# Will this change to a Trainium2 kernel pass its check?

The kernel runs 3 model parts in a row (pe, gru, lumina) on the 8 cores of one Trainium2 chip. It is written with Tile and Bass and kept as a source tree under src/, which a build step joins into one file. The check builds it, runs it in the instruction-level simulator with the race detector on, and compares the outputs with a reference. The source before the change passes.

## The change

~~~diff
--- a/src/common/banks.py
+++ b/src/common/banks.py
@@ -22,7 +22,8 @@
     ("gate_h", (4,), "gru", "gru", ()),
     ("state", (5, 6), "down", "gru", ()),
     ("warm_gru", (7,), "gru", "gru", ()),
-    ("late", (1, 3), "gru", "gru_out", ("gate_rx", "gate_z")),
+    ("shift", (7, 3), "gru", "gru", ("gate_z", "warm_gru")),
+    ("late", (1, 3), "gru", "gru_out", ("gate_rx", "gate_z", "shift")),
     ("norm_x", (0, 2), "gru_out", "l_in", ()),
     ("rows1_late", (5,), "gru_out", "l_in", ()),
     ("angles", (7,), "l_in", "l_in", ()),
--- a/src/common/consts.py
+++ b/src/common/consts.py
@@ -6,6 +6,7 @@
     ("k_minus", 1024, (P, P), BF, "start", "end"),
     ("k_neghalf", 3200, (P, 1), F32, "start", "end"),
     ("k_eps", 3232, (P, 2), F32, "start", "end"),
+    ("k_32th", 3968, (P, 1), BF, "start", "end"),
 )
 EPS_COLS = (1e-5, 1e-6)
 def tables():
@@ -23,6 +24,7 @@
     batch.load(nc.scalar, sb.k_mats[:, :, :].rearrange("p a b -> p (a b)"), packed[:, :])
     batch.load(nc.scalar, sb.k_minus[:, :], minus[:, :])
     nc.gpsimd.memset(sb.k_neghalf[:, :], -0.5)
+    nc.gpsimd.memset(sb.k_32th[:, :], 1 / 32)
     for i, eps in enumerate(EPS_COLS):
         inst = nc.gpsimd.memset(sb.k_eps[:, i : i + 1], eps)
     k.pool.chain(inst)
--- a/src/gru/layer.py
+++ b/src/gru/layer.py
@@ -19,9 +19,13 @@
         if c == 0:
             state.first(self.k, self.g, self.small, self.blank)
         self.last = mark
-def run(k, entry, start):
+def run(k, entry, start, fold):
     g, late = entry.g, output.Output(k, 2, 1, banks.of("late"))
-    steps.run(k, g, entry.last, {0: start, steps.STEPS - 1: late.seed})
+    def seed():
+        k.pe.after(k.act, fold.rows)
+        late.seed()
+    fills = {s: fold.scale for s in range(1, 5)} | {5: fold.keep_shift}
+    steps.run(k, g, entry.last, {0: start, 4: fold.shift, 5: seed}, fills)
     tables.use(k, tables.ATTENTION)
     return g, late
 def early_rows(k, g):
--- a/src/gru/plan.py
+++ b/src/gru/plan.py
@@ -21,6 +21,6 @@
     ("g_n", A0 + 27392, (P, 192), F32, "gru", "gru"),
     ("g_t", A0 + 28160, (P, 192), F32, "gru", "gru"),
     ("g_y1", W_DN + 16384, (P, 2, 768), BF, "gru", "l_wo"),
-    ("g_yT", W_DN + 19456, (P, 6, 64), BF, "gru", "l_wo"),
+    ("g_yT", A0 + 17664, (P, 6, 64), BF, "gru", "l_wo"),
 )
 
--- a/src/gru/steps.py
+++ b/src/gru/steps.py
@@ -41,7 +41,7 @@
     for call in pieces[KC + 1 :]:
         call()
     return [*marks, of_state(k, g, s, "z", z, False)]
-def gates(k, g, s, marks):
+def gates(k, g, s, marks, fill):
     nc, sb = k.nc, k.sb
     rx, z, h = sb.bank(BANKS_RX[s // 2 % 2]), sb.bank(BANKS_Z[s // 2 % 2]), sb.bank(BANK_H)
     k.act.after(k.pe, marks[0])
@@ -50,6 +50,7 @@
     k.dve.after(k.pe, marks[1])
     k.dve.chain(nc.vector.tensor_mul(sb.g_t[:, :], sb.g_r[:, :], h[:, 0:EACH]))
     g.added[s] = k.dve.mark(nc.vector.tensor_add(sb.g_t[:, :], sb.g_t[:, :], rx[:, EACH : 2 * EACH]))
+    fill()
     k.act.after(k.pe, marks[2])
     k.act.after(k.dve, g.read.get(s - 1))
     sig_z = k.act.mark(nc.scalar.activation(out=sb.g_z[:, :], in_=z[:, 0:EACH], func=ACT.Sigmoid))
@@ -60,21 +61,21 @@
     zh = k.dve.mark(state.old(k, sb.g_zhb[:, :]))
     k.dve.after(k.act, tanh)
     return zh, k.dve.mark(state.minus_new(k, sb.g_nub[:, :]))
-def run(k, g, y_last, calls):
+def run(k, g, y_last, calls, fills):
     sb = k.sb
     for i in range(2):
         k.stream.wait(k.pe, f"g_w_in{i}")
     k.pe.after(k.dve, y_last)
     pieces = []
     for s in range(STEPS):
-        zh, new = gates(k, g, s, products(k, g, s))
+        zh, new = gates(k, g, s, products(k, g, s), fills.get(s, lambda: None))
         if s % 2 == 0 and s + 2 < STEPS:
             pieces = pair_pieces(k, s // 2 + 1)
         ahead, behind = FILL[s % 2]
         for call in pieces[:ahead]:
             call()
-        if not pieces:
-            warm(k, BANK_SPARE, 3 if s + 1 < STEPS else 2)
+        if s + 1 == STEPS:
+            warm(k, BANK_SPARE, 2)
         if s in calls:
             calls[s]()
         state.turn(k, g, s + 1, zh, new, lambda: state.old(k, sb.g_zh[:, :]))
--- a/src/lumina/config.py
+++ b/src/lumina/config.py
@@ -8,6 +8,5 @@
 EPS = 1e-6
 SCALE = 0.125
 GRU_WIDTH = 768
-ORDER = tuple(range(12))
 SHIFT_A, GAIN_A, GATE_A, SHIFT_M, GAIN_M, GATE_M = range(6)
 
--- a/src/lumina/enter.py
+++ b/src/lumina/enter.py
@@ -1,8 +1,8 @@
 from src.common import banks, consts, norm, rope
 from src.common.lines import Batch
 from src.common.names import ACT, ALU, P
-from src.lumina import load, mod
-from src.lumina.config import EPS, GRU_WIDTH, ORDER, OWN, SHIFT_A, XC
+from src.lumina import load
+from src.lumina.config import EPS, GRU_WIDTH, OWN, XC
 BANK_ANGLES, BANKS_NORM = banks.of("angles"), banks.of("norm_x")
 def norm_and_send(k, g, late):
     nc, sb = k.nc, k.sb
@@ -39,17 +39,8 @@
     return angles.copied
 def blank(k):
     nc, sb = k.nc, k.sb
-    nc.vector.memset(sb.l_qa[64:128, :, :], 0.0)
-    nc.vector.memset(sb.l_ka[64:128, :, :], 1.0)
-    return k.dve.mark(nc.vector.memset(sb.l_va[:, :, :, :], 1.0))
-def spread(k, gains):
-    sb, marks = k.sb, []
-    k.act.after(k.dve, gains)
-    k.dve.after(k.dve, gains)
-    for i, c in enumerate(ORDER):
-        dst = sb.l_hT[:, c].rearrange("p (r t) -> p r t", t=32)
-        line = (k.dve, k.act, k.dve)[i % 3]
-        k.x.arrived(line, "nall")
-        marks.append((line, norm.affine(k, line, dst, sb.l_nall[:, :, c % XC], sb.l_g1[:, c : c + 1], mod.vector(k, SHIFT_A, c))))
-    return marks
+    k.pool.after(k.pe, k.down_done)
+    nc.gpsimd.memset(sb.l_qa[64:128, :, :], 0.0)
+    k.pool.chain(nc.gpsimd.memset(sb.l_ka[64:128, :, :], 1.0))
+    return k.pool.mark(nc.gpsimd.memset(sb.l_va[:, :, :, :], 1.0))
 
--- /dev/null
+++ b/src/lumina/fold.py
@@ -0,0 +1,51 @@
+from src.common import banks
+from src.common.names import ACT, ALU, P
+from src.lumina.config import KC, SHIFT_A, XC
+BANKS_SHIFT = banks.of("shift")
+PARTS = ((0, 384), (384, 192))
+class Fold:
+    def __init__(self, k):
+        self.k, self.scaled, self.folded, self.rows = k, [], [], 0
+        sb = k.sb
+        self.first = (sb.l_f0, sb.l_f1, sb.l_f2, sb.l_f3, sb.l_f4, sb.l_f5)
+    def ready(self, line):
+        for i in range(5):
+            self.k.stream.wait(line, f"l_qkv{i}")
+        line.after(self.k.dve, self.k.gains)
+    def scale(self):
+        k, c = self.k, len(self.scaled)
+        self.ready(k.act)
+        inst = k.nc.scalar.activation(out=self.first[c][:, :], in_=k.sb.l_w_qkv[:, c], func=ACT.Copy, scale=k.sb.l_g1[:, c : c + 1])
+        self.scaled.append(k.act.mark(inst))
+    def shift(self):
+        k, sb = self.k, self.k.sb
+        self.ready(k.pe)
+        for c in range(KC):
+            j = c % 4
+            lhs = sb.l_sh[:, c : c + 1].broadcast_to([P, 32])
+            for bank, (at, n) in zip(BANKS_SHIFT, PARTS):
+                out = sb.bank(bank)[32 * j : 32 * j + 32, 0:n]
+                inst = k.nc.tensor.matmul(out, lhsT=lhs, rhs=sb.l_w_qkv[:, c, at : at + n], start=c < 4, stop=c >= KC - 4, skip_group_check=True)
+        self.shifted = k.pe.mark(inst)
+    def keep_shift(self):
+        k = self.k
+        k.act.after(k.pe, self.shifted)
+        for bank, (at, n) in zip(BANKS_SHIFT, PARTS):
+            self.rows = k.act.mark(k.nc.scalar.copy(k.sb.l_brow[:, at : at + n], k.sb.bank(bank)[:, 0:n]))
+    def weights(self):
+        k, sb = self.k, self.k.sb
+        k.dve.after(k.pe, self.shifted)
+        for c in range(XC):
+            k.dve.after(k.act, self.scaled[c])
+            w = sb.l_w_qkv
+            inst = k.nc.vector.scalar_tensor_tensor(
+                out=w[:, c], in0=w[:, c + XC], scalar=sb.l_g1[:, c + XC : c + XC + 1], in1=self.first[c][:, :], op0=ALU.mult, op1=ALU.add
+            )
+            self.folded.append(k.dve.mark(inst))
+    def seed(self, out, at, n, turned):
+        k, sb = self.k, self.k.sb
+        k.pe.after(k.act, self.rows)
+        rows, by = sb.l_brow[:, at : at + n], sb.k_32th[:, :].broadcast_to([P, out.shape[1] if turned else P])
+        lhs, rhs = (rows, by) if turned else (by, rows)
+        k.nc.tensor.matmul(out, lhsT=lhs, rhs=rhs, start=True, stop=False, skip_group_check=True)
+
--- a/src/lumina/layer.py
+++ b/src/lumina/layer.py
@@ -1,4 +1,4 @@
-from src.lumina import attention, enter, load, mod, output, project
+from src.lumina import attention, enter, load, output, project
 def prefetch_early(k):
     for key, out, in_ in load.projection_weights(k):
         k.stream.push(key, out, in_, [(k.pe, k.up_done[7])])
@@ -10,8 +10,8 @@
         self.batch, self.mark = enter.load_angles(k), None
     def make(self, k):
         self.mark = enter.tables(k, self.batch)
-def project_heads(k, angles, ones):
-    return project.run(k, enter.spread(k, mod.gains(k)), angles, ones)
+def project_heads(k, fold, angles, ones):
+    return project.run(k, fold, angles, ones)
 def weigh_heads(k, turns, v):
     output.partials(k, attention.run(k, turns, v))
 def middle(k, x):
--- a/src/lumina/mod.py
+++ b/src/lumina/mod.py
@@ -1,6 +1,6 @@
 from src.common import banks, vectors
 from src.common.names import ACT, P
-from src.lumina.config import GAIN_A, GAIN_M, KC
+from src.lumina.config import GAIN_A, GAIN_M, KC, SHIFT_A
 BANK = banks.of("mod")
 def vector(k, which, c=0, count=1):
     at = KC * which + c
@@ -39,6 +39,7 @@
 def gains(k):
     nc, sb = k.nc, k.sb
     k.x.arrived(k.dve, "mod")
+    nc.vector.tensor_copy(sb.l_sh[:, :], vector(k, SHIFT_A, 0, KC))
     nc.vector.tensor_scalar_add(sb.l_g1[:, :], vector(k, GAIN_A, 0, KC), 1.0)
     return k.dve.mark(nc.vector.tensor_scalar_add(sb.l_g2[:, :], vector(k, GAIN_M, 0, KC), 1.0))
 
--- a/src/lumina/plan.py
+++ b/src/lumina/plan.py
@@ -1,5 +1,5 @@
 from src.common.names import BF, F32, P
-from src.pe.plan import A0
+from src.pe.plan import A0, W_DN
 W0 = 68608
 V0 = 4096
 L0, L1 = A0, A0 + 29184 + 18048
@@ -24,7 +24,15 @@
     ("l_cx", L0 + 1920, (P, 6, 32), F32, "l_in", "l_in"),
     ("l_sqx", L0 + 2688, (P, 6, 32), BF, "l_in", "l_in"),
     ("l_rx", L0 + 3072, (P, 2, 32), F32, "l_in", "l_in"),
-    ("l_nall", L0 + 7680, (P, 8, 6, 32), BF, "up", "l_in"),
+    ("l_nall", L0 + 7680, (P, 8, 6, 32), BF, "up", "l_qkv"),
+    ("l_sh", 3936, (P, 12), BF, "start", "end"),
+    ("l_brow", W0 + 22272, (P, 576), BF, "gru", "l_qkv"),
+    ("l_f0", L0 + 5120, (P, 576), F32, "gru", "l_in"),
+    ("l_f1", L0 + 10752, (P, 576), F32, "gru", "l_in"),
+    ("l_f2", L0 + 13056, (P, 576), F32, "gru", "l_in"),
+    ("l_f3", L0 + 15360, (P, 576), F32, "gru", "l_in"),
+    ("l_f4", L0 + 52480, (P, 576), F32, "gru", "l_in"),
+    ("l_f5", W0 + 19968, (P, 576), F32, "gru", "l_in"),
     ("l_xT", L1, (P, 6, 32), BF, "l_in", "l_wo"),
     ("l_angx", W0 + 84480, (P, 8, 2, 32, 2), BF, "gru", "l_in"),
     ("l_angn", W0 + 86528, (P, 2, 2, 32), BF, "gru", "l_in"),
@@ -32,16 +40,15 @@
     ("l_sinT", W0 + 87296, (P, 256), BF, "gru", "l_qkv"),
     ("l_recv", V0, (P, 8, 384), BF, "l_in", "l_down"),
     ("l_h2all", V0 + 6144, (P, 8, 12, 32), BF, "l_in", "l_ff"),
-    ("l_hT", V0 + 12288, (P, 12, 256), BF, "l_in", "l_qkv"),
     ("l_sq", V0 + 18432, (P, 3, 256), BF, "l_qkv", "l_qkv"),
     ("l_rs", V0 + 19968, (P, 3, 256), F32, "l_qkv", "l_qkv"),
     ("l_ln", V0 + 23040, (P, 3, 256), F32, "l_qkv", "l_qkv"),
     ("l_qg", V0 + 26112, (P, 3, 256), BF, "l_qkv", "l_qkv"),
     ("l_t1", V0 + 27648, (P, 3, 256), BF, "l_qkv", "l_qkv"),
     ("l_t2", V0 + 29184, (P, 3, 256), BF, "l_qkv", "l_qkv"),
-    ("l_qa", V0 + 30720, (P, 3, 256), BF, "l_in", "l_att"),
-    ("l_ka", V0 + 32256, (P, 3, 256), BF, "l_in", "l_att"),
-    ("l_va", V0 + 33792, (P, 2, 3, 128), BF, "l_in", "l_att"),
+    ("l_qa", W_DN + 19456, (P, 3, 256), BF, "gru", "l_att"),
+    ("l_ka", W_DN + 20992, (P, 3, 256), BF, "gru", "l_att"),
+    ("l_va", W_DN + 22528, (P, 2, 3, 128), BF, "gru", "l_att"),
     ("l_PT", V0 + 35328, (P, 3, 2, 256), BF, "l_att", "l_att"),
     ("l_lnr", V0 + 38400, (P, 2, 256), F32, "l_att", "l_att"),
     ("l_rl", V0 + 40448, (P, 2, 256), F32, "l_att", "l_att"),
--- a/src/lumina/project.py
+++ b/src/lumina/project.py
@@ -1,8 +1,7 @@
 from src.common import banks, consts, norm, rope, vectors
 from src.common.names import ACT, ALU, P
-from src.lumina.config import EPS, KC, ORDER, TOKENS
+from src.lumina.config import EPS, TOKENS, XC
 BANKS, BANKS_MEAN, BANKS_V = banks.of("pack"), banks.of("mean"), banks.of("l_v")
-LOADS = (("l_qkv0",), ("l_qkv1",), ("l_qkv2", "l_qkv3"))
 def packs(sb):
     low, high = slice(0, 64), slice(64, 128)
     return (
@@ -10,14 +9,17 @@
         ("lumina_gk", [(low, sb.l_ka[0:64, 0]), (high, sb.l_ka[0:64, 1])]),
         ("lumina_gqk", [(low, sb.l_qa[0:64, 2]), (high, sb.l_ka[0:64, 2])]),
     )
-def product(k, i, h):
+def seed(k, fold):
+    for i in range(3):
+        fold.seed(k.sb.bank(BANKS[i])[:, 0:TOKENS], i * P, P, True)
+    for t in range(2):
+        fold.seed(k.sb.bank(BANKS_V[t])[:, 0:192], 384, 192, False)
+def product(k, i, fold):
     nc, sb = k.nc, k.sb
     ps = sb.bank(BANKS[i])[:, 0:TOKENS]
-    for key in LOADS[i]:
-        k.stream.wait(k.pe, key)
-    for j, c in enumerate(ORDER):
-        k.pe.after(*h[j])
-        inst = nc.tensor.matmul(ps, lhsT=sb.l_w_qkv[:, c, i * P : (i + 1) * P], rhs=sb.l_hT[:, c], start=(j == 0), stop=(j == KC - 1))
+    for c in range(XC):
+        k.pe.after(k.dve, fold.folded[c])
+        inst = nc.tensor.matmul(ps, lhsT=sb.l_w_qkv[:, c, i * P : (i + 1) * P], rhs=sb.l_nall[:, :, c], start=False, stop=(c == XC - 1), skip_group_check=True)
     raw = k.pe.mark(inst)
     k.act.after(k.pe, raw)
     return raw, k.act.mark(nc.scalar.activation(out=sb.l_sq[:, i], in_=ps, func=ACT.Square))
@@ -30,33 +32,36 @@
     k.dve.after(k.pe, raw)
     k.dve.after(k.act, m)
     return k.dve.mark(nc.vector.scalar_tensor_tensor(out=sb.l_qg[:, i], in0=sb.bank(BANKS[i])[:, 0:TOKENS], scalar=vectors.col(k, gain), in1=sb.l_rs[:, i], op0=ALU.mult, op1=ALU.mult))
-def values(k, t, h):
+def values(k, t):
     nc, sb = k.nc, k.sb
     ps = sb.bank(BANKS_V[t])[:, 0:192]
-    k.stream.wait(k.pe, "l_qkv4")
-    for c in range(KC):
-        inst = nc.tensor.matmul(ps, lhsT=sb.l_hT[:, c, t * P : (t + 1) * P], rhs=sb.l_w_qkv[:, c, 384:576], start=(c == 0), stop=(c == KC - 1))
+    for c in range(XC):
+        for i in range(4):
+            rows = ps[32 * i : 32 * i + 32]
+            inst = nc.tensor.matmul(rows, lhsT=sb.l_nall[:, 4 * t + i, c], rhs=sb.l_w_qkv[:, c, 384:576], start=False, stop=(c == XC - 1), skip_group_check=True)
     k.act.after(k.pe, k.pe.mark(inst))
     for head in range(3):
         at = 64 * (head % 2)
         inst = nc.scalar.copy(sb.l_va[:, t, head, at : at + 64], ps[:, 64 * head : 64 * head + 64])
     return k.act.mark(inst)
-def run(k, h, tables, ones):
+def run(k, fold, tables, ones):
     sb = k.sb
     raws, squares, turns = {}, {}, {}
     plan = packs(sb)
     k.pe.after(k.act, tables)
-    raws[0], squares[0] = product(k, 0, h)
-    raws[1], squares[1] = product(k, 1, h)
+    seed(k, fold)
+    k.x.arrived(k.pe, "nall")
+    raws[0], squares[0] = product(k, 0, fold)
+    raws[1], squares[1] = product(k, 1, fold)
     normed = {0: head_norm(k, 0, raws[0], squares[0], plan[0][0])}
-    raws[2], squares[2] = product(k, 2, h)
+    raws[2], squares[2] = product(k, 2, fold)
     normed[1] = head_norm(k, 1, raws[1], squares[1], plan[1][0])
-    k.act.after(k.dve, ones)
-    values(k, 0, h)
+    k.act.after(k.pool, ones)
+    values(k, 0)
     normed[2] = head_norm(k, 2, raws[2], squares[2], plan[2][0])
     for i in range(3):
         if i == 1:
-            v = values(k, 1, h)
+            v = values(k, 1)
         k.dve.after(k.act, tables)
         turns[i] = rope.rotate(k, sb.l_qg[:, i], (k.dve, normed[i]), TOKENS, sb.l_cosT[:, :], sb.l_sinT[:, :], BANKS[i], (k.dve, normed[i]), sb.l_t1[:, i], sb.l_t2[:, i], plan[i][1])
     return turns, v
--- a/src/main.py
+++ b/src/main.py
@@ -17,6 +17,7 @@
         self.pool, self.sp = Line(tc, nc.gpsimd, "pool"), Line(tc, nc.sync, "sp")
         self.stream, self.x = Stream(tc, self.sp), Exchange(tc, nc)
         self.up_done, self.wo_done, self.down_done, self.cols, self.mod, self.norms, self.send_free = {}, 0, 0, 0, 0, None, 0
+        self.gains = 0
         self.sb = Arena(tc.nc, [*consts.ROWS, *vectors.ROWS, *pe_plan.ROWS, *gru_plan.ROWS, *lumina_plan.ROWS])
         consts.name_matrices(self.sb)
 def input_shard_spec():
--- a/src/pe/layer.py
+++ b/src/pe/layer.py
@@ -60,6 +60,7 @@
         k.x.departed(line, k.x.sent)
     gru_layer.prefetch(k)
     lumina_layer.prefetch_early(k)
+    k.gains = mod.gains(k)
     entry = gru_layer.Entry(k, gru_layer.small_loads(k, [(k.pe, k.wo_done)]))
     return mlp.down(k, act, x2_mark, entry.chunk), entry
 
--- a/src/schedule.py
+++ b/src/schedule.py
@@ -5,7 +5,7 @@
 from src.common.warm import warm
 from src.gru import layer as gru
 from src.gru.output import rows as rows_of
-from src.lumina import enter, plan
+from src.lumina import enter, fold, plan
 from src.lumina import layer as lumina
 from src.lumina import mlp as mlp_of_lumina
 from src.pe import layer as pe
@@ -18,10 +18,12 @@
     y0, y1, y2 = Rows(k, "y0", 160, 1024), Rows(k, "y1", 96, 768), Rows(k, "y2", 32, 1536)
     with passage(k, "trunk", plan.trunk_use(sb.rows), (), (y0, y1)):
         y, entry = pe.run(k)
-        angles = lumina.Angles(k)
-        g, late = gru.run(k, entry, lambda: lumina.prefetch_late(k))
+        angles, ones, folded = lumina.Angles(k), enter.blank(k), fold.Fold(k)
+        g, late = gru.run(k, entry, lambda: lumina.prefetch_late(k), folded)
         x = enter.norm_and_send(k, g, late)
-        ones = enter.blank(k)
+        folded.scale()
+        folded.scale()
+        folded.weights()
         last = rows_of(k, sb.l_xT[:, :, :], (k.dve, x), banks.of("rows1_late"), sb.g_y1[:, 1], k.act)
         wide, narrow = mlp.rows(k, y)
         k.pe.after(k.dve, narrow)
@@ -29,7 +31,7 @@
         k.x.arrived(k.pool, "nall")
         y0.send(k, 0, 128, sb.pe_y0n[:, 0], (k.act, wide))
         y0.send(k, 128, 32, sb.pe_y0n[0:32, 1], (k.dve, narrow))
-        turns, v = lumina.project_heads(k, angles.mark, ones)
+        turns, v = lumina.project_heads(k, folded, angles.mark, ones)
         y1.send(k, 64, 32, sb.g_y1[0:32, 1], (k.act, last))
         y1.send(k, 0, 64, sb.g_y1[0:64, 0], gru.early_rows(k, g))
     with passage(k, "heads", plan.HEADS_USE):
~~~

## Review

The diff gives gates in src/gru/steps.py a fill argument and run a fills argument, hangs fold.shift on step 4 and a seed with a wait for fold.rows on step 5, and keeps the warm call for the last step alone. Which engine calls stand around fill() and calls[s] in each step, and which banks do the steps and the remaining warm call name?

~~~text
$ cat -n src/gru/steps.py | sed -n '1,80p'
1	from src.common import banks
2	from src.common.names import ACT
3	from src.common.warm import warm
4	from src.gru import state
5	from src.gru.config import EACH, FIRST_BLOCK, GROUPS, KC, SEQ, STEPS
6	BANKS_RX, BANKS_Z, BANK_H, BANK_SPARE = banks.of("gate_rx"), banks.of("gate_z"), banks.of("gate_h"), banks.of("warm_gru")
7	GATES = {"r": slice(0, 1), "z": slice(1, 2), "n": slice(2, 3), "r n": slice(0, 3, 2)}
8	FILL = ((5, 1), (7, 1))
9	class Steps:
10	    def __init__(self):
11	        self.heads, self.tails, self.state, self.read, self.added = {}, {}, {}, {}, {}
12	def by_gate(k, lhs, rows, gates, out, start, stop):
13	    cols = GATES[gates]
14	    n = EACH * len(range(3)[cols])
15	    gate = rows.rearrange("p (g n) -> p g n", g=3)
16	    for j in range(GROUPS):
17	        rhs = gate[:, cols, EACH * j : EACH * (j + 1)]
18	        inst = k.nc.tensor.matmul(out[32 * j : 32 * j + 32, 0:n], lhsT=lhs, rhs=rhs, start=start, stop=stop, skip_group_check=True)
19	    return inst
20	def input_pieces(k, pair, gates, out):
21	    sb, x0 = k.sb, SEQ * (FIRST_BLOCK + 2 * pair)
22	    calls = [lambda c=c: by_gate(k, sb.pe_y0[:, c, x0 : x0 + 2 * SEQ], sb.g_w_in[:, c], gates, out, c == 0, False) for c in range(KC)]
23	    return [*calls, lambda: by_gate(k, sb.k_ones[0:1, 0:32], sb.g_b_in[:, :], gates, out, False, True)]
24	def pair_pieces(k, pair):
25	    rx, z = input_pieces(k, pair, "r n", k.sb.bank(BANKS_RX[pair % 2])), input_pieces(k, pair, "z", k.sb.bank(BANKS_Z[pair % 2]))
26	    return [*rx, z[0], z[-1], *z[1:-1]]
27	def of_state(k, g, s, gate, out, start):
28	    for c in range(KC):
29	        k.pe.after(k.act if c < 4 else k.dve, (g.heads if c < 4 else g.tails)[s])
30	        inst = by_gate(k, k.sb.g_hT[:, c, s], k.sb.g_w_back[:, c], gate, out, start and c == 0, c == KC - 1)
31	    return k.pe.mark(inst)
32	def products(k, g, s):
33	    sb, pair = k.sb, s // 2
34	    rx, z, h = sb.bank(BANKS_RX[pair % 2]), sb.bank(BANKS_Z[pair % 2]), sb.bank(BANK_H)
35	    pieces = pair_pieces(k, 0) if s == 0 else []
36	    for call in pieces[: KC + 1]:
37	        call()
38	    for i in range(8):
39	        k.stream.wait(k.pe, f"g_w_back{i}")
40	    marks = [of_state(k, g, s, "r", rx, False), of_state(k, g, s, "n", h, s % 2 == 0)]
41	    for call in pieces[KC + 1 :]:
42	        call()
43	    return [*marks, of_state(k, g, s, "z", z, False)]
44	def gates(k, g, s, marks):
45	    nc, sb = k.nc, k.sb
46	    rx, z, h = sb.bank(BANKS_RX[s // 2 % 2]), sb.bank(BANKS_Z[s // 2 % 2]), sb.bank(BANK_H)
47	    k.act.after(k.pe, marks[0])
48	    sig_r = k.act.mark(nc.scalar.activation(out=sb.g_r[:, :], in_=rx[:, 0:EACH], func=ACT.Sigmoid))
49	    k.dve.after(k.act, sig_r)
50	    k.dve.after(k.pe, marks[1])
51	    k.dve.chain(nc.vector.tensor_mul(sb.g_t[:, :], sb.g_r[:, :], h[:, 0:EACH]))
52	    g.added[s] = k.dve.mark(nc.vector.tensor_add(sb.g_t[:, :], sb.g_t[:, :], rx[:, EACH : 2 * EACH]))
53	    k.act.after(k.pe, marks[2])
54	    k.act.after(k.dve, g.read.get(s - 1))
55	    sig_z = k.act.mark(nc.scalar.activation(out=sb.g_z[:, :], in_=z[:, 0:EACH], func=ACT.Sigmoid))
56	    k.act.after(k.dve, g.added[s])
57	    tanh = k.act.mark(nc.scalar.activation(out=sb.g_n[:, :], in_=sb.g_t[:, :], func=ACT.Tanh))
58	    k.dve.after(k.act, sig_z)
59	    k.dve.after(k.dve, g.state[s - 1])
60	    zh = k.dve.mark(state.old(k, sb.g_zhb[:, :]))
61	    k.dve.after(k.act, tanh)
62	    return zh, k.dve.mark(state.minus_new(k, sb.g_nub[:, :]))
63	def run(k, g, y_last, calls):
64	    sb = k.sb
65	    for i in range(2):
66	        k.stream.wait(k.pe, f"g_w_in{i}")
67	    k.pe.after(k.dve, y_last)
68	    pieces = []
69	    for s in range(STEPS):
70	        zh, new = gates(k, g, s, products(k, g, s))
71	        if s % 2 == 0 and s + 2 < STEPS:
72	            pieces = pair_pieces(k, s // 2 + 1)
73	        ahead, behind = FILL[s % 2]
74	        for call in pieces[:ahead]:
75	            call()
76	        if not pieces:
77	            warm(k, BANK_SPARE, 3 if s + 1 < STEPS else 2)
78	        if s in calls:
79	            calls[s]()
80	        state.turn(k, g, s + 1, zh, new, lambda: state.old(k, sb.g_zh[:, :]))
~~~

The steps show shift() running on the PE at the end of step 4 ahead of state.turn, and seed() at step 5; which banks gate_rx, gate_z and warm_gru hold was not among those lines. From banks.of and the diff hunk in src/common/banks.py: which bank numbers do shift, gate_z, warm_gru, late, down and up hold, and what does each row's last field check?

~~~text
$ cat -n src/common/banks.py | sed -n '1,75p'
1	from src.common.stages import STAGES
2	ROWS = (
3	    ("tile", (0, 1), "start", "qkv", ()),
4	    ("q", (2,), "start", "qkv", ()),
5	    ("k", (3,), "start", "qkv", ()),
6	    ("pair", (4, 5), "start", "qkv", ()),
7	    ("v", (6,), "start", "qkv", ()),
8	    ("spare", (7,), "start", "qkv", ()),
9	    ("max", (0, 1, 2, 3), "qkv", "att", ("tile", "q", "k")),
10	    ("score", (4, 5), "att", "att", ()),
11	    ("out", (6, 7), "att", "att", ()),
12	    ("own", (2, 3), "wo", "wo", ()),
13	    ("wo", (0, 1, 2, 3), "wo", "wo", ("own",)),
14	    ("norm", (4, 5), "wo", "wo", ()),
15	    ("mod", (7,), "wo", "up", ()),
16	    ("warm_wo", (6,), "wo", "wo", ()),
17	    ("up", (0, 1, 2, 3, 6, 7, 4, 5), "up", "up", ("mod",)),
18	    ("down", (0, 1, 2, 3), "down", "down", ()),
19	    ("rows0", (4, 7), "gru_out", "gru_out", ()),
20	    ("gate_rx", (0, 1), "gru", "gru", ()),
21	    ("gate_z", (2, 3), "gru", "gru", ()),
22	    ("gate_h", (4,), "gru", "gru", ()),
23	    ("state", (5, 6), "down", "gru", ()),
24	    ("warm_gru", (7,), "gru", "gru", ()),
25	    ("late", (1, 3), "gru", "gru_out", ("gate_rx", "gate_z")),
26	    ("norm_x", (0, 2), "gru_out", "l_in", ()),
27	    ("rows1_late", (5,), "gru_out", "l_in", ()),
28	    ("angles", (7,), "l_in", "l_in", ()),
29	    ("pack", (0, 1, 2), "l_qkv", "l_qkv", ()),
30	    ("mean", (3, 4, 5), "l_qkv", "l_qkv", ()),
31	    ("rows1_early", (3, 4), "l_qkv", "l_qkv", ("mean",)),
32	    ("l_v", (6, 7), "l_qkv", "l_qkv", ()),
33	    ("l_score", (0, 1, 2), "l_att", "l_att", ()),
34	    ("l_max", (3, 4, 5), "l_att", "l_att", ()),
35	    ("l_out", (3, 4, 5), "l_att", "l_att", ("l_max",)),
36	    ("l_row", (6, 7), "l_att", "l_att", ()),
37	    ("warm_att", (7,), "l_att", "l_att", ("l_row",)),
38	    ("part", (0, 1, 2, 6), "l_wo", "l_wo", ()),
39	    ("sum", (7, 0), "l_wo", "l_wo", ("part",)),
40	    ("l_norm", (3, 4), "l_wo", "l_wo", ()),
41	    ("warm_wo2", (5,), "l_wo", "l_wo", ()),
42	    ("gate", (0, 2), "l_ff", "l_ff", ()),
43	    ("gated", (1, 6), "l_ff", "l_ff", ()),
44	    ("part2", (3, 4, 5, 7), "l_down", "l_down", ()),
45	    ("sum2", (0, 6), "l_down", "l_down", ()),
46	    ("rows2", (1, 2), "l_down", "l_down", ()),
47	)
48	def checked(rows):
49	    stage, table = STAGES.index, {}
50	    for i, (name, banks, first, last, _) in enumerate(rows):
51	        for other, others, a, b, _ in rows[:i]:
52	            meet = stage(first) <= stage(b) and stage(a) <= stage(last) and set(banks) & set(others)
53	            assert not meet or other in rows[i][4], (other, name)
54	        table[name] = banks
55	    return table
56	TABLE = checked(ROWS)
57	def of(name):
58	    banks = TABLE[name]
59	    return banks[0] if len(banks) == 1 else banks
~~~

Shift holds banks 7 and 3, warm_gru holds 7 and gate_z holds 2 and 3; checked() tests shared banks in overlapping stages, except for the names in the last field, and no run-time order. First hazard: the warm call of steps.py line 77 stands ahead of seed's wait while ACT reads bank 7 in keep_shift. What does warm, imported on line 3 of steps.py, write, and after what wait?

~~~text
$ cat -n src/common/warm.py | sed -n '1,30p'
1	def warm(k, bank, count):
2	    rhs = k.sb.k_mats[:, :, :].rearrange("p a b -> p (a b)")
3	    for _ in range(count):
4	        k.nc.tensor.matmul(k.sb.bank(bank), lhsT=k.sb.k_ident[:, :], rhs=rhs, start=True, stop=True)
~~~

The two warm matmuls write the whole of the given bank with start=True and no wait of their own, so in step 5 bank 7 is open. The steps.py lines printed so far stop at 80, inside run. What stands after line 80 in each step, and does it change pieces, or put any PE wait on ACT between keep_shift and the warm of step 5?

~~~text
$ cat -n src/gru/steps.py | sed -n '80,100p'
80	        state.turn(k, g, s + 1, zh, new, lambda: state.old(k, sb.g_zh[:, :]))
81	        for call in pieces[ahead : ahead + behind]:
82	            call()
83	        pieces = pieces[ahead + behind :]
84	        if s + 1 < STEPS:
85	            state.keep(k, g, s)
86	    assert not pieces
87	    return g
~~~

The same diff lines call after, mark and chain on k.pe, k.act and k.dve; src/lumina/enter.py imports Batch from src/common/lines.py. Do after and mark place semaphore waits and increments on the engine itself, so that a matmul without a preceding after has no order with ACT, and what do the counts compare with?

~~~text
$ cat -n src/common/lines.py | sed -n '1,80p'
1	class Line:
2	    def __init__(self, tc, engine, name):
3	        self.e, self.name = engine, name
4	        self.sem = tc.alloc_semaphore(f"line_{name}")
5	        self.n = 0
6	        self.seen = {}
7	    def mark(self, inst):
8	        inst.then_inc(self.sem, 1)
9	        self.n += 1
10	        return self.n
11	    def chain(self, inst):
12	        value = self.mark(inst)
13	        self.after(self, value)
14	        return value
15	    def after(self, line, value):
16	        if value and self.seen.get(line.name, 0) < value:
17	            self.e.wait_ge(line.sem, value)
18	            self.seen[line.name] = value
19	class Batch:
20	    def __init__(self, tc, name):
21	        self.name, self.sem, self.n = name, tc.alloc_semaphore(f"batch_{name}"), 0
22	    def load(self, engine, out, in_):
23	        engine.dma_start(out=out, in_=in_).then_inc(self.sem, 16)
24	        self.n += 16
25	        return self
26	    def done(self, line):
27	        if line.seen.get(self.name, 0) < self.n:
28	            line.e.wait_ge(self.sem, self.n)
29	            line.seen[self.name] = self.n
~~~

Line 83 shortens pieces and no PE wait stands between products(5) and the warm of step 5; in lines.py after is a bare wait_ge and mark a then_inc, so this matmul has no such wait. From sb.bank and k.sb in the diff: where are the bank views, the Arena and the passage made, and does anything there order accesses or check overlap?

~~~text
$ grep -rnE 'class Arena|def bank|def passage|def checked|alloc_psum|psum_pool|psum|tile_critical|critical|no_sync|race|def clash|overlap|assert ' src
src/gru/steps.py:86:    assert not pieces
src/common/arena.py:11:def clash(a, b):
src/common/arena.py:16:class Arena:
src/common/arena.py:20:            assert a[1] % 32 == 0 and FIRST + a[1] + row_bytes(a[2], a[3]) <= END, a
src/common/arena.py:22:                assert not clash(a, b), (a, b)
src/common/arena.py:27:        self._psum = nc.alloc_psum_tensor("psum_banks", [P, 8 * BANK], F32)
src/common/arena.py:30:        return [*(self._whole[n][tuple(slice(None) for _ in shapes[n])] for n in names), self._psum[:, :]]
src/common/arena.py:31:    def bank(self, first, count=1):
src/common/arena.py:32:        return self._psum[:, first * BANK : (first + count) * BANK]
src/common/arena.py:33:    def bank_bf(self, first, count=1):
src/common/sections.py:3:def passage(k, name, uses, rows=(), sends=()):
src/common/sections.py:8:    with k.tc.tile_critical(name=name, done=done):
src/common/banks.py:48:def checked(rows):
src/common/banks.py:53:            assert not meet or other in rows[i][4], (other, name)
src/common/vectors.py:30:    assert i + count <= rows
src/build.py:87:            assert isinstance(n.ctx, ast.Load) and n.lineno == n.end_lineno, f"{at}: not supported"
~~~

Those lines show PSUM as one tensor in src/common/arena.py line 27, bank() as a plain slice on line 32, row tests on lines 20 to 22 and a tile_critical passage in src/common/sections.py; no order between accesses appears. Does the library's race detector cover PSUM, and does it decide by happens-before or by simulated time?

~~~text
$ grep -rnE '[Rr]ace.?(detect|check|condition)|happens.before|vector.?clock|detect_race' lib/concourse
(library or docs, not printed)
~~~

The library result pointed to lib/concourse/race_detector.pyi line 2, a Rust stub; happens-before or PSUM coverage was not shown. What do the stub's lines say of PSUM and of the order that clears two accesses?

~~~text
$ grep -rnE . lib/concourse/race_detector.pyi
(library or docs, not printed)
~~~

The stub's lines 44 to 47 say that two engines in one PSUM bank and partition quadrant with nothing ordering them is a conflict, reads included, so bank 7 in step 5 counts. From g.heads, g.tails and state.turn in steps.py: on which ACT and DVE instructions do heads[5] and tails[5] stand, and do they come before gates(5)?

~~~text
$ cat -n src/gru/state.py | sed -n '1,70p'
1	from src.common import banks
2	from src.common.names import ALU, P
3	from src.gru.config import EACH, GROUPS, SEQ
4	BANK_A, BANK_B = banks.of("state")
5	SWAP = [(i + 16) % 32 for i in range(32)]
6	def columns(matrix, parity, groups=slice(0, GROUPS)):
7	    return matrix.rearrange("p (j two b) -> p j two b", j=GROUPS, two=2)[:, groups, parity]
8	def turn_part(k, part, matrix, parity, first, last):
9	    nc, rhs = k.nc, columns(matrix, parity)
10	    flags = dict(start=first, stop=last, skip_group_check=True)
11	    a, b = (k.sb.bank(bank)[:, 0 : GROUPS * SEQ] for bank in (BANK_A, BANK_B))
12	    head = k.pe.mark(nc.tensor.matmul(a, lhsT=part[:, 0:P], rhs=rhs, **flags))
13	    return head, k.pe.mark(nc.tensor.matmul(b, lhsT=part[:, EACH - P : EACH], rhs=rhs, **flags))
14	def keep_turned(k, g, s, marks):
15	    nc, sb = k.nc, k.sb
16	    at = SEQ * (s % 2)
17	    dst = sb.g_hT[:, :, s, at : at + SEQ]
18	    a, b = (sb.bank(bank)[:, 0 : GROUPS * SEQ].rearrange("p (j b) -> p j b", b=SEQ) for bank in (BANK_A, BANK_B))
19	    k.act.after(k.pe, marks[0])
20	    g.heads[s] = k.act.mark(nc.scalar.copy(dst[:, 0:4], a))
21	    k.dve.after(k.pe, marks[1])
22	    nc.vector.tensor_copy(dst[0:64, 4:6], b[64:128, 0:GROUPS:2])
23	    g.tails[s] = k.dve.mark(nc.vector.tensor_copy(dst[64:128, 4:6], b[64:128, 1:GROUPS:2]))
24	def first(k, g, small, blank):
25	    small.done(k.dve)
26	    small.done(k.pe)
27	    g.state[-1] = k.dve.mark(k.nc.vector.tensor_copy(k.sb.g_h[:, :], k.sb.g_hb[:, :]))
28	    k.act.after(k.pool, blank)
29	    k.dve.after(k.pool, blank)
30	    keep_turned(k, g, 0, turn_part(k, k.sb.g_hb, k.sb.k_ident, 0, True, True))
31	def blank(k):
32	    return k.pool.chain(k.nc.gpsimd.memset(k.sb.g_hT[:, :, :, :], 0.0))
33	def turn(k, g, s, zh, new, between):
34	    sb, parity = k.sb, (s - 1) % 2
35	    k.pe.after(k.dve, zh)
36	    turn_part(k, sb.g_zhb, sb.k_ident, parity, True, False)
37	    k.pe.after(k.dve, new)
38	    marks = turn_part(k, sb.g_nub, sb.k_minus[:, :], parity, False, True)
39	    between()
40	    keep_turned(k, g, s, marks)
41	def old(k, out):
42	    return k.nc.vector.tensor_mul(out, k.sb.g_z[:, :], k.sb.g_h[:, :])
43	def minus_new(k, out):
44	    return k.nc.vector.scalar_tensor_tensor(out=out, in0=k.sb.g_z[:, :], scalar=1.0, in1=k.sb.g_n[:, :], op0=ALU.subtract, op1=ALU.mult)
45	def keep(k, g, s):
46	    nc, sb = k.nc, k.sb
47	    g.read[s] = k.dve.chain(minus_new(k, sb.g_nu[:, :]))
48	    k.dve.chain(nc.vector.tensor_sub(sb.g_hs[:, :], sb.g_zh[:, :], sb.g_nu[:, :]))
49	    g.state[s] = k.dve.mark(nc.vector.stream_shuffle(sb.g_h[:, :], sb.g_hs[:, :], SWAP))
~~~

They come before: heads[5] and tails[5] are set by turn(5) at the end of step 4, ahead of gates(5), and turn(6)'s waits on zh and new follow the warm, so bank 7 stays open. Second hazard: placements of l_f0 to l_f5, l_brow, l_sh, l_qa, l_ka, l_va, g_yT. What bases, sizes and stages do the rows of src/pe/plan.py have, which src/lumina/plan.py imports A0 and W_DN from?

~~~text
$ grep -rnE . src/pe/plan.py
1:from src.common.names import BF, F32, P
2:W_QKV, W_O, W_UP, W_DN, A0 = 4096, 10240, 26624, 92160, 157696
3:X_TILES = W_DN + 45056
4:DN_HEAD = 16
5:ROWS = (
6:    ("w_qkv", W_QKV, (P, 3, 8, P), BF, "start", "qkv"),
7:    ("w_o", W_O, (P, 8, 1024), BF, "start", "wo"),
8:    ("w_up", W_UP, (P, 8, 8, 512), BF, "start", "up"),
9:    ("w_dn", W_DN, (P, DN_HEAD, 1024), BF, "start", "down"),
10:    ("w_dn_tail", W_DN + DN_HEAD * 2048, (P, 32 - DN_HEAD, 1024), BF, "att", "down"),
11:    ("pe_x", X_TILES, (P, 10, 1024), BF, "start", "qkv"),
12:    ("pe_hT", A0, (P, 8, 1280), BF, "start", "qkv"),
13:    ("pe_hn", W_DN + 32768, (P, 4, 1024), BF, "start", "qkv"),
14:    ("pe_qb", A0 + 24576, (P, 2, 512), BF, "start", "qkv"),
15:    ("pe_t1", A0 + 26624, (P, 2, 512), BF, "start", "qkv"),
16:    ("pe_t2", W_DN + 40960, (P, 2, 512), BF, "start", "qkv"),
17:    ("pe_cvb", A0 + 28672, (P, P), F32, "start", "qkv"),
18:    ("pe_qa", A0 + 29184, (P, 2, 1280), BF, "start", "att"),
19:    ("pe_ka", A0 + 34304, (P, 2, 1280), BF, "start", "att"),
20:    ("pe_va", A0 + 39424, (P, 10, 256), BF, "start", "att"),
21:    ("pe_cosT", A0 + 44544, (P, 1280), BF, "start", "qkv"),
22:    ("pe_sinT", A0 + 47104, (P, 1280), BF, "start", "qkv"),
23:    ("pe_mixall", A0 + 49664, (P, 8, 160), BF, "start", "wo"),
24:    ("v_bqkv", A0 + 53504, (1, 3, P), BF, "start", "qkv"),
25:    ("pe_angn", A0 + 52224, (P, 2, 10, 32), BF, "start", "qkv"),
26:    ("pe_angx", W_DN + 43008, (P, 8, 2, 32, 2), BF, "start", "qkv"),
27:    ("pe_PT0", A0, (P, 10, 512), BF, "att", "att"),
28:    ("pe_PT1", A0 + 10240, (P, 10, 512), BF, "att", "att"),
29:    ("pe_m2", A0 + 20480, (P, 2, 4, 2), F32, "att", "att"),
30:    ("pe_m1", A0 + 20608, (P, 2, 4), BF, "att", "att"),
31:    ("pe_ln", A0 + 20672, (P, 512), F32, "att", "att"),
32:    ("pe_rl", A0 + 22720, (P, 512), F32, "att", "att"),
33:    ("pe_mix", A0 + 24768, (P, 8, 160), BF, "att", "wo"),
34:    ("pe_xo", A0 + 44544, (P, 2, 1024), BF, "att", "att"),
35:    ("pe_xT", A0 + 52224, (P, 8, 160), BF, "att", "wo"),
36:    ("pe_x2", A0, (P, 8, 160), F32, "wo", "down"),
37:    ("pe_x2b", A0 + 5120, (P, 8, 160), BF, "wo", "wo"),
38:    ("pe_c", A0 + 7680, (P, 8, 160), F32, "wo", "wo"),
39:    ("pe_sq", A0 + 12800, (P, 8, 160), BF, "wo", "wo"),
40:    ("pe_h2", A0 + 15360, (P, 8, 160), BF, "wo", "up"),
(45 lines in all)
~~~

The rows of src/pe/plan.py put w_dn at W_DN until stage down and pe_x2 at A0 for 5120 bytes until down; lines 41 to 45 were not shown. Against those and the rows in the diff: what other rows of src/lumina/plan.py, from which the hunk comes, lie at L0, W0 and V0 near the new ones, and until which stage?

~~~text
$ grep -rnE '"(gru|gru_out|l_in|l_qkv|l_ff|l_down|l_wo|l_att|end|up|down)"\)?,|USE|trunk_use' src/lumina/plan.py
7:    ("l_w_qkv", W0, (P, 12, 576), BF, "down", "l_qkv"),
8:    ("l_w_o", W0 + 13824, (P, 2, 1536), BF, "down", "l_wo"),
13:    ("l_w_gate", W0 + 47616, (P, 12, 512), BF, "gru", "l_ff"),
14:    ("l_w_up", W0 + 59904, (P, 12, 512), BF, "gru", "l_ff"),
15:    ("l_w_down", W0 + 72192, (P, 4, 1536), BF, "gru", "l_down"),
17:    ("l_modown", 3296, (P, 9), F32, "start", "gru"),
18:    ("l_mod", 3360, (P, 8, 9), F32, "start", "end"),
19:    ("l_g1", 3648, (P, 12), F32, "start", "end"),
20:    ("l_g2", 3712, (P, 12), F32, "start", "end"),
21:    ("l_th", 3776, (P, 12), F32, "start", "gru"),
22:    ("l_c0", 3872, (P, 12), F32, "start", "gru"),
23:    ("l_nT", L0 + 1536, (P, 6, 32), BF, "l_in", "l_in"),
24:    ("l_cx", L0 + 1920, (P, 6, 32), F32, "l_in", "l_in"),
25:    ("l_sqx", L0 + 2688, (P, 6, 32), BF, "l_in", "l_in"),
26:    ("l_rx", L0 + 3072, (P, 2, 32), F32, "l_in", "l_in"),
27:    ("l_nall", L0 + 7680, (P, 8, 6, 32), BF, "up", "l_in"),
28:    ("l_xT", L1, (P, 6, 32), BF, "l_in", "l_wo"),
29:    ("l_angx", W0 + 84480, (P, 8, 2, 32, 2), BF, "gru", "l_in"),
30:    ("l_angn", W0 + 86528, (P, 2, 2, 32), BF, "gru", "l_in"),
31:    ("l_cosT", W0 + 86784, (P, 256), BF, "gru", "l_qkv"),
32:    ("l_sinT", W0 + 87296, (P, 256), BF, "gru", "l_qkv"),
33:    ("l_recv", V0, (P, 8, 384), BF, "l_in", "l_down"),
34:    ("l_h2all", V0 + 6144, (P, 8, 12, 32), BF, "l_in", "l_ff"),
35:    ("l_hT", V0 + 12288, (P, 12, 256), BF, "l_in", "l_qkv"),
36:    ("l_sq", V0 + 18432, (P, 3, 256), BF, "l_qkv", "l_qkv"),
37:    ("l_rs", V0 + 19968, (P, 3, 256), F32, "l_qkv", "l_qkv"),
38:    ("l_ln", V0 + 23040, (P, 3, 256), F32, "l_qkv", "l_qkv"),
39:    ("l_qg", V0 + 26112, (P, 3, 256), BF, "l_qkv", "l_qkv"),
40:    ("l_t1", V0 + 27648, (P, 3, 256), BF, "l_qkv", "l_qkv"),
41:    ("l_t2", V0 + 29184, (P, 3, 256), BF, "l_qkv", "l_qkv"),
42:    ("l_qa", V0 + 30720, (P, 3, 256), BF, "l_in", "l_att"),
43:    ("l_ka", V0 + 32256, (P, 3, 256), BF, "l_in", "l_att"),
44:    ("l_va", V0 + 33792, (P, 2, 3, 128), BF, "l_in", "l_att"),
45:    ("l_PT", V0 + 35328, (P, 3, 2, 256), BF, "l_att", "l_att"),
46:    ("l_lnr", V0 + 38400, (P, 2, 256), F32, "l_att", "l_att"),
47:    ("l_rl", V0 + 40448, (P, 2, 256), F32, "l_att", "l_att"),
48:    ("l_m2", V0 + 42496, (P, 6), BF, "l_att", "l_att"),
49:    ("l_mix", V0 + 42528, (P, 2, 256), BF, "l_att", "l_wo"),
50:    ("l_send", V0 + 43552, (P, 8, 12, 32), BF, "l_wo", "l_down"),
51:    ("l_x2", V0 + 18432, (P, 12, 32), F32, "l_wo", "l_down"),
(54 lines in all)
~~~

Lines 7 to 15 of src/lumina/plan.py show l_w_o ending at W0 + 19968, where l_f5 starts, and l_w_gate starting at W0 + 47616, where l_va ends (W_DN + 24064); 14 of the 54 matching lines of that file were not shown. From the g_yT hunk: which rows of src/gru/plan.py lie at A0 beside l_f0 to l_f4 and g_yT?

~~~text
$ grep -rnE . src/gru/plan.py
1:from src.common.names import BF, F32, P
2:from src.pe.plan import A0, W_DN
3:W0 = 4096
4:G0 = A0 + 29184 + 10240
5:ROWS = (
6:    ("g_w_in", W0, (P, 6, 2304), BF, "down", "gru"),
7:    ("g_w_back", W0 + 27648, (P, 6, 2304), BF, "down", "gru"),
8:    ("g_w_o", W0 + 55296, (P, 6, 768), BF, "down", "l_wo"),
9:    ("g_h", G0, (P, 192), F32, "down", "gru"),
10:    ("g_hs", G0 + 768, (P, 192), F32, "gru", "gru"),
11:    ("g_hb", G0 + 1536, (P, 192), BF, "down", "gru"),
12:    ("g_hT", G0 + 1920, (P, 6, 7, 32), BF, "down", "l_wo"),
13:    ("g_zh", G0 + 4608, (P, 192), F32, "gru", "gru"),
14:    ("g_nu", G0 + 5376, (P, 192), F32, "gru", "gru"),
15:    ("g_zhb", G0 + 6144, (P, 192), BF, "gru", "gru"),
16:    ("g_nub", G0 + 6528, (P, 192), BF, "gru", "gru"),
17:    ("g_b_in", G0 + 6912, (1, 2304), BF, "down", "gru"),
18:    ("g_b_o", G0 + 11520, (1, 768), BF, "down", "l_wo"),
19:    ("g_r", A0 + 25856, (P, 192), F32, "gru", "gru"),
20:    ("g_z", A0 + 26624, (P, 192), F32, "gru", "gru"),
21:    ("g_n", A0 + 27392, (P, 192), F32, "gru", "gru"),
22:    ("g_t", A0 + 28160, (P, 192), F32, "gru", "gru"),
23:    ("g_y1", W_DN + 16384, (P, 2, 768), BF, "gru", "l_wo"),
24:    ("g_yT", W_DN + 19456, (P, 6, 64), BF, "gru", "l_wo"),
25:)
~~~

The gru/plan.py rows show g_b_o ending at A0 + 39424 + 11520 + 1536 = A0 + 52480, where l_f4 starts, and no row of that file between A0 and A0 + 25856, so l_f0 to l_f3 and g_yT meet none of these rows. Bank 7 in step 5 stays unordered. Does the check report a data race between keep_shift and the warm matmuls?

## Verdict

1. The change puts the shift product in banks 7 and 3 at the end of step 4, ACT copies them out in keep_shift during step 5, and the two warm matmuls of step 5 stay in bank 7.
2. Before, the diff shows bank 7 in the GRU steps only as the warm bank, and the printed step code reads nothing from it.
3. Now keep_shift (the step 5 fill) waits for shifted, which orders the read after the shift. The opposite order is missing: warm.py has no wait, and the PE waits of products(5) are on heads[5] and tails[5], set through turn(5) in step 4 (state.py lines 20 and 23) before gates(5). The wait on fold.rows is in seed, called at steps.py line 79, after the warm of line 77; the waits on zh and new come later still, in turn(6).
4. Bank 3 is closed: sig_z(3) precedes heads[4] on ACT, PE waits for heads[4] before the shift, and seed waits for rows before late.seed.
5. banks.py tests no run-time order and allows the pair by name, so the build likely accepts it.
6. Memory: l_f4, l_f5, l_va and g_yT fit against the rows read; lines 41 to 45 of pe/plan.py and the last 14 matches in lumina/plan.py were not read. The stream order of l_qkv0 to l_qkv4 and the pool order of blank are open, weighed as less likely.
7. The race detector stub counts an unordered PSUM bank access, reads included. The run likely ends in a data race on bank 7.

Forecast: data race.

## The check

~~~text
tile_stack_pe_gru_lumina.py: 47 modules, 1934 lines
E   concourse.bass_interp.WorkerRaceCondition: Worker process crashed during simulation: 1 (exit code 1), 2 (exit code 1), 3 (exit code 1), 4 (exit code 1), 5 (exit code 1), 6 (exit code 1), 7 (exit code 1), 8 (exit code 1)
E   Worker 1 raised bass_rust.PsumBankConflict: PSUM bank conflict (core 0): PE WRITE(psum_banks) and the earlier Activation READ(psum_banks) both use PSUM bank 7, partitions 0-31, and nothing orders them: the earlier instruction is Activation instruction #172 and engine PE is only synchronized with Activation instructions through #170. Two engines may not access one 2048-byte PSUM bank within the same 32-partition quadrant at the same time, reads included and whether or not their bytes overlap (here partitions 0-127 on Activation and 0-127 on PE): the bank is one single-ported RAM per partition and the hardware does not arbitrate. On trn2 the NEFF runs to completion and NRT reports TRAINIUM_NC_ERROR_TYPE_PSUM_COLLISION (NRT_EXEC_COMPLETED_WITH_ERR, code 1004), a colliding read can return corrupted data and a colliding Activation or DVE write is mostly dropped; measured for every pairing of a PE write, an Activation read or write and a DVE read or write in one block, clean across quadrants and across banks. Order the two with a semaphore wait, or put them on different banks. (neuron-
E   Prior Instruction I-3417 : ACT TensorCopy out=[dt.bfloat16@timed_kernel/l_brow_197_set:[[576, 128], [1, 384]]] in=[dt.float32@psum_banks_set+3584:[[4096, 128], [1, 384]]]  update:S[line_act]++1 layer=timed_kernel
E   Current Instruction I-3428 :  PE Matmult out=[dt.float32@psum_banks_set+3584:[[4096, 128], [1, 512]]] in=[dt.bfloat16@timed_kernel/k_mats_101_set:[[512, 128], [1, 512]], dt.bfloat16@timed_kernel/k_mats_101_set:[[512, 128], [1, 128]]] start_tensor_calc=True stop_tensor_calc=True tile_size=(128, 128) tile_position=(0, 0)  layer=timed_kernel
E   Prior READ AP: PhysicalAccessPattern(ap=[[4096, 128], [1, 384]], offset=3584, dtype=dt.float32, dynamic_ap_info=None, memref='psum_banks', memsetref='psum_banks_set', shape_register=None, bass_ap=None)
E   Current WRITE AP: PhysicalAccessPattern(ap=[[4096, 128], [1, 512]], offset=3584, dtype=dt.float32, dynamic_ap_info=None, memref='psum_banks', memsetref='psum_banks_set', shape_register=None, bass_ap=None)
E   Prior Instruction Traceback:
E     File "test_sim_stack_pe_gru_lumina.py", line 1161, in test_tile_stack_pe_gru_lumina
E       _rtest()
E     File "test_sim_stack_pe_gru_lumina.py", line 867, in test_tile_stack_pe_gru_lumina
E       _ret = tile_stack_pe_gru_lumina_kernel(tc, ins, outs)
E     File "src/main.py:36, in tile_stack_pe_gru_lumina_kernel
E       schedule__run(k)
E     File "src/schedule.py:15, in schedule__run
E       schedule__stages(k)
E     File "src/schedule.py:22, in schedule__stages
E       g, late = gru_layer__run(k, entry, lambda: lumina_layer__prefetch_late(k), folded)
E     File "src/gru/layer.py:28, in gru_layer__run
E       gru_steps__run(k, g, entry.last, {0: start, 4: fold.shift, 5: seed}, fills)
E     File "src/gru/steps.py:71, in gru_steps__run
E       zh, new = gru_steps__gates(k, g, s, gru_steps__products(k, g, s), fills.get(s, lambda: None))
E     File "src/gru/steps.py:53, in gru_steps__gates
E       fill()
E     File "src/lumina/fold.py:34, in keep_shift
E       self.rows = k.act.mark(k.nc.scalar.copy(k.sb.l_brow[:, at : at + n], k.sb.bank(bank)[:, 0:n]))
E   Current Instruction Traceback:
E     File "test_sim_stack_pe_gru_lumina.py", line 1161, in test_tile_stack_pe_gru_lumina
E       _rtest()
E     File "test_sim_stack_pe_gru_lumina.py", line 867, in test_tile_stack_pe_gru_lumina
E       _ret = tile_stack_pe_gru_lumina_kernel(tc, ins, outs)
E     File "src/main.py:36, in tile_stack_pe_gru_lumina_kernel
E       schedule__run(k)
E     File "src/schedule.py:15, in schedule__run
E       schedule__stages(k)
E     File "src/schedule.py:22, in schedule__stages
E       g, late = gru_layer__run(k, entry, lambda: lumina_layer__prefetch_late(k), folded)
E     File "src/gru/layer.py:28, in gru_layer__run
E       gru_steps__run(k, g, entry.last, {0: start, 4: fold.shift, 5: seed}, fills)
E     File "src/gru/steps.py:78, in gru_steps__run
E       common_warm__warm(k, gru_steps__BANK_SPARE, 2)
E     File "src/common/warm.py:4, in common_warm__warm
E       k.nc.tensor.matmul(k.sb.bank(bank), lhsT=k.sb.k_ident[:, :], rhs=rhs, start=True, stop=True)
E   (The other workers' errors are in this exception's `raised`, and on stderr.)
1 failed
~~~

## Finding the cause

The check reports PsumBankConflict on bank 7: the PE warm matmul of steps.py line 78 against the ACT copy of fold.py line 34, so the answer is yes. A bank whose readers PE has already passed in step 5 could take the warm writes. Which places over the whole of src/ name warm_gru, BANK_SPARE, gate_rx or late's seed?

~~~text
$ grep -rnE 'warm_gru|BANK_SPARE|gate_rx|BANKS_RX|"late"|def seed|seed\(' src
src/pe/first.py:16:    angles = rope.Tables(sb.pe_angx, project.BANK_SPARE)
src/pe/first.py:27:            norm.turn(k, n, t - 2, banks.of("tile"), project.BANK_SPARE, IDLE.get(t, 0))
src/pe/first.py:52:        project.turn(k, p, 2, CHUNKS[2], angles.copied, 0, project.BANK_SPARE)
src/pe/layer.py:13:        self.early, self.late, self.consts, self.qkv = (Batch(tc, n) for n in ("early", "late", "consts", "qkv"))
src/pe/layer.py:33:    k.cols = vectors.turn(k, loads.late, project.BANK_SPARE)
src/pe/project.py:4:BANK_Q, BANK_K, BANKS_TURN, BANK_V, BANK_SPARE = (banks.of(n) for n in ("q", "k", "pair", "v", "spare"))
src/gru/output.py:8:    def seed(self):
src/gru/layer.py:23:    g, late = entry.g, output.Output(k, 2, 1, banks.of("late"))
src/gru/layer.py:24:    def seed():
src/gru/layer.py:26:        late.seed()
src/gru/layer.py:34:    early.seed()
src/gru/steps.py:6:BANKS_RX, BANKS_Z, BANK_H, BANK_SPARE = banks.of("gate_rx"), banks.of("gate_z"), banks.of("gate_h"), banks.of("warm_gru")
src/gru/steps.py:25:    rx, z = input_pieces(k, pair, "r n", k.sb.bank(BANKS_RX[pair % 2])), input_pieces(k, pair, "z", k.sb.bank(BANKS_Z[pair % 2]))
src/gru/steps.py:34:    rx, z, h = sb.bank(BANKS_RX[pair % 2]), sb.bank(BANKS_Z[pair % 2]), sb.bank(BANK_H)
src/gru/steps.py:46:    rx, z, h = sb.bank(BANKS_RX[s // 2 % 2]), sb.bank(BANKS_Z[s // 2 % 2]), sb.bank(BANK_H)
src/gru/steps.py:78:            warm(k, BANK_SPARE, 2)
src/common/banks.py:20:    ("gate_rx", (0, 1), "gru", "gru", ()),
src/common/banks.py:24:    ("warm_gru", (7,), "gru", "gru", ()),
src/common/banks.py:25:    ("shift", (7, 3), "gru", "gru", ("gate_z", "warm_gru")),
src/common/banks.py:26:    ("late", (1, 3), "gru", "gru_out", ("gate_rx", "gate_z", "shift")),
src/lumina/output.py:6:BANKS, BANKS_SUM, BANKS_NORM, BANK_SPARE = (banks.of(n) for n in ("part", "sum", "l_norm", "warm_wo2"))
src/lumina/output.py:26:    warm(k, BANK_SPARE, 5)
src/lumina/output.py:40:        consts.eps(k, EPS), BANKS_NORM, sb.l_h2[:, :, :], sb.l_g2[:, :], mod.vector(k, SHIFT_M, 0, KC), lambda i: warm(k, BANK_SPARE, (4, 8)[i]), gather,
src/lumina/project.py:12:def seed(k, fold):
src/lumina/project.py:14:        fold.seed(k.sb.bank(BANKS[i])[:, 0:TOKENS], i * P, P, True)
src/lumina/project.py:16:        fold.seed(k.sb.bank(BANKS_V[t])[:, 0:192], 384, 192, False)
src/lumina/project.py:52:    seed(k, fold)
src/lumina/fold.py:45:    def seed(self, out, at, n, turned):
src/lumina/attention.py:5:BANKS_MAX, BANKS_ROW, BANKS_SCORE, BANKS_OUT, BANK_SPARE = (banks.of(n) for n in ("l_max", "l_row", "l_score", "l_out", "warm_att"))
src/lumina/attention.py:29:        warm(k, BANK_SPARE, 1)
src/lumina/attention.py:32:    warm(k, BANK_SPARE, 8)
~~~

The whole of src/ names warm_gru in steps.py line 6 and its rows in banks.py, and uses the BANK_SPARE of steps.py only at line 78 of that file. Bank 1 belongs to gate_rx for pair 1 and to late afterwards. Does Output.seed, found at src/gru/output.py line 8, start its accumulation with start=True, so that warm values left in bank 1 do no harm?

~~~text
$ cat -n src/gru/output.py | sed -n '1,45p'
1	from src.common.names import P
2	from src.gru.config import FIRST_BLOCK, KC, SEQ
3	PAIR = 2 * SEQ
4	class Output:
5	    def __init__(self, k, first, pairs, banks):
6	        self.k, self.first, self.pairs, self.n, self.each = k, first, pairs, PAIR * pairs, KC // len(banks)
7	        self.banks = [k.sb.bank(bank)[:, 0 : self.each * self.n].rearrange("p (m t) -> p m t", t=self.n) for bank in banks]
8	    def seed(self):
9	        k, sb, x0 = self.k, self.k.sb, SEQ * FIRST_BLOCK + PAIR * self.first
10	        chunk = [self.banks[m // self.each][:, m % self.each] for m in range(KC)]
11	        for m in range(KC):
12	            rhs = sb.pe_y0[:, m, x0 : x0 + self.n]
13	            k.nc.tensor.matmul(chunk[m], lhsT=sb.k_ident[:, :], rhs=rhs, start=m % self.each == 0, stop=False, skip_group_check=True)
14	        for m in range(KC):
15	            lhs = sb.g_b_o[:, m * P : (m + 1) * P]
16	            k.nc.tensor.matmul(chunk[m], lhsT=lhs, rhs=sb.k_ones[0:1, 0 : self.n], start=False, stop=False, skip_group_check=True)
17	        for i in range(8):
18	            k.stream.wait(k.pe, f"g_w_o{i}")
19	    def add(self, g, i):
20	        k, sb = self.k, self.k.sb
21	        last = 2 * (self.first + self.pairs)
22	        for chunks, line, marks in ((range(4), k.act, g.heads), (range(4, KC), k.dve, g.tails)):
23	            k.pe.after(line, marks[last])
24	            for m in range(self.each):
25	                at = (self.each * i + m) * P
26	                for c in chunks:
27	                    lhs = sb.g_w_o[:, c, at : at + P]
28	                    inst = self.product(i, m, lhs, c)
29	        return k.pe.mark(inst)
30	    def product(self, i, m, lhs, c):
31	        out, at = self.banks[i][:, m], 64 * self.first + 48
32	        cols = self.k.sb.g_hT[:, c].rearrange("p s b -> p (s b)")
33	        for pair in range(self.pairs):
34	            rhs = cols[:, at + 64 * pair : at + 64 * pair + PAIR]
35	            inst = self.k.nc.tensor.matmul(out[:, PAIR * pair : PAIR * (pair + 1)], lhsT=lhs, rhs=rhs, start=False, stop=c == KC - 1, skip_group_check=True)
36	        return inst
37	def rows(k, x, mark, bank, out, line):
38	    n = x.shape[2]
39	    ps = k.sb.bank_bf(bank)[0:n, 0 : KC * P]
40	    k.pe.after(*mark)
41	    for m in range(KC):
42	        inst = k.nc.tensor.transpose(ps[:, m * P : (m + 1) * P], x[:, m], k.sb.k_ident[:, :])
43	    line.after(k.pe, k.pe.mark(inst))
44	    return line.mark((k.nc.scalar.copy if line is k.act else k.nc.vector.tensor_copy)(out[0:n], ps))
~~~

Output.seed shows start on the first chunk of each bank (output.py line 13), as it already needed after gate_rx, so leftovers in bank 1 do no harm. Bank 1 last serves pair 1: ACT reads it in sig_r(3), DVE in added[3], both ahead of heads[4] and tails[4], which products(4) awaits. Does the kernel pass with the warm matmuls of step 5 in bank 1?

The message names a PE write to PSUM bank 7 against an earlier ACT read with nothing ordering them. The read is the copy of 384 columns in keep_shift (fold.py line 34), which the change hangs on step 5 as a fill; the write is the first warm matmul of step 5 (steps.py line 78, warm.py line 4). PE waits in products(5) for heads[5] and tails[5], marked in turn(5) of step 4 before keep_shift is issued, and then runs the warm matmuls; the wait for fold.rows comes one call later, in seed (layer.py line 25). The change set it off with the new row ("shift", (7, 3), ...) in banks.py, which puts the shift sums into the bank of warm_gru while one warm call stays there.

~~~diff
--- a/src/common/banks.py
+++ b/src/common/banks.py
@@ -21,9 +21,9 @@
     ("gate_z", (2, 3), "gru", "gru", ()),
     ("gate_h", (4,), "gru", "gru", ()),
     ("state", (5, 6), "down", "gru", ()),
-    ("warm_gru", (7,), "gru", "gru", ()),
-    ("shift", (7, 3), "gru", "gru", ("gate_z", "warm_gru")),
-    ("late", (1, 3), "gru", "gru_out", ("gate_rx", "gate_z", "shift")),
+    ("warm_gru", (1,), "gru", "gru", ("gate_rx",)),
+    ("shift", (7, 3), "gru", "gru", ("gate_z",)),
+    ("late", (1, 3), "gru", "gru_out", ("gate_rx", "gate_z", "warm_gru", "shift")),
     ("norm_x", (0, 2), "gru_out", "l_in", ()),
     ("rows1_late", (5,), "gru_out", "l_in", ()),
     ("angles", (7,), "l_in", "l_in", ()),
~~~

The kernel likely passes: the warm matmuls of step 5 then write bank 1, whose ACT and DVE readers of step 3 PE has already awaited, late.seed restarts that bank on the same engine, and bank 7 keeps the shift sums until ACT has copied them. No wait is added.

~~~text
tile_stack_pe_gru_lumina.py: 47 modules, 1934 lines
Relative error of output 0 in the simulator: 2.944e-03
Relative error of output 1 in the simulator: 4.073e-03
Relative error of output 2 in the simulator: 4.553e-03
1 passed
~~~

## Why

The change gives shift banks 7 and 3, and ACT copies bank 7 into l_brow in keep_shift (src/lumina/fold.py) during step 5. The warm matmuls of that step (src/gru/steps.py line 78) still write bank 7. warm has no wait; the wait for fold.rows (src/gru/layer.py line 25) follows it on PE. The check raised PsumBankConflict between that copy (ACT instruction 172) and a warm matmul; PE was synchronized with ACT only through 170. With warm_gru in bank 1 and no wait added, the check passed; bank 1's readers in step 3 precede heads[4] and tails[4], which products(4) awaits. The runs do not test an earlier wait for fold.rows. In these runs, warm matmuls without a wait failed in a bank with an ACT read that PE had not awaited, and held where no such read was outstanding.

Read before the verdict: src/gru/steps.py:1-80, src/common/banks.py:1-75, src/common/warm.py:1-30, src/gru/steps.py:80-100, src/common/lines.py:1-80, src/gru/state.py:1-70.
